# Will this change to a Trainium2 kernel pass its check?

The kernel runs 3 model parts in a row (ditxl, bertb, codegen350) on the 8 cores of one Trainium2 chip. It is written with Tile and Bass and kept as a source tree under src/, which a build step joins into one file. The check builds it, runs it in the instruction-level simulator with the race detector on, and compares the outputs with a reference. The source before the change passes.

## The change

~~~diff
--- a/src/bertb/layer.py
+++ b/src/bertb/layer.py
@@ -8,10 +8,10 @@
 PE = "S0 S1 S2 S3 T0 S4 T1 S5 T2 X0 T3 T4 T5 X1"
 DVE = "S0 S1 S2 T0 S3 T1 S4 T2 S5 T3 X0 T4 T5 X1"
 def run(c):
-    codegen.early_down(c)
     loads.vectors(c)
+    loads.down(c, 0)
     qkv.values_sp(c)
-    loads.late(c)
+    loads.down(c, 1)
     codegen.run(c)
     codegen.late(c)
     qkv.pool(c)
--- a/src/bertb/loads.py
+++ b/src/bertb/loads.py
@@ -3,8 +3,8 @@
 from src.bertb.config import MY_T
 from src.bertb.plan import VECTORS
 from src.ditxl.loads import LOADS as BEFORE
-PARTS = {"up": 6, "q": 2, "k": 2, "v": 2, "o": 2, "down": 6, "next_up": 2, "next_down": 2}
-NAMES = [n for w in ("up", "q", "k", "v", "o", "next_up", "next_down", *VECTORS, "down") for n in (names(w, PARTS[w]) if w in PARTS else [w])]
+PARTS = {"up": 6, "q": 2, "k": 2, "v": 2, "o": 2, "down": 6, "next_up": 2}
+NAMES = [n for w in ("up", "q", "k", "v", "o", "next_up", *VECTORS, "down") for n in (names(w, PARTS[w]) if w in PARTS else [w])]
 AT = {n: BEFORE + i for i, n in enumerate(NAMES)}
 LOADS = BEFORE + len(NAMES)
 KEYS = dict(zip(VECTORS, ("b_v", "b_o", "g_a", "b_a", "b_down", "g_m", "b_m")))
@@ -20,9 +20,10 @@
 def vectors(c):
     for n in VECTORS:
         issue(c, AT[n], c.a[n][:], c.x[f"bertb_{KEYS[n]}"][:].partition_broadcast(MY_T))
-def late(c):
-    c.sp.wait_ge(c.s.rx_k, PER_SEND)
-    issue_parts(c, AT, "down", PARTS["down"], c.a["bw_down"][:], c.x["bertb_w_down"][:, :].rearrange("(k p) c -> p k c", p=128))
+def down(c, i):
+    src = c.x["bertb_w_down"][:, :].rearrange("(k p) c -> p k c", p=128)
+    for n in range(3 * i, 3 * i + 3):
+        issue(c, AT[f"down.{n}"], c.a["bw_down"][:, 4 * n : 4 * n + 4], src[:, 4 * n : 4 * n + 4])
 def parts(weight):
     return [AT[n] for n in names(weight, PARTS[weight])]
 
--- a/src/bertb/qkv.py
+++ b/src/bertb/qkv.py
@@ -69,6 +69,7 @@
     g.tensor_tensor(a["bt"][:], a["bba"][:], a["bbd"][:], ALU.add)
     g.tensor_tensor(a["bx1"][:], a["dy"][0:MY_T, 0:D], a["bbo"][:], ALU.add).then_inc(s.b_pool, 1)
 def values_sp(c):
+    c.sp.wait_ge(c.s.rx_k, exchange.PER_SEND)
     c.sp.wait_ge(c.s.rx_v, exchange.PER_SHARED)
     c.sp.dma_start(out=c.a["bv_all"][:], in_=v_all(c)[:, :].rearrange("(s p) (h e) -> p s h e", p=128, h=HEADS)).then_inc(c.s.bv_in, 16)
 
--- a/src/codegen350/loads.py
+++ b/src/codegen350/loads.py
@@ -1,9 +1,9 @@
 from src.bertb.mlp import y_all
-from src.common.exchange import PER_SEND, PER_SHARED
+from src.common.exchange import PER_SHARED
 from src.common.stream import issue, issue_parts, names
 from src.bertb.loads import AT as EARLY, LOADS as BEFORE
 from src.codegen350.config import B, I, J
-NAMES = ["cos", "sin", "wq", "wk", "wv", "k0", "k1", "k2", "k3", "bd", "o0", "o1", "v0", "v1", "v2", "v3"]
+NAMES = ["cos", "sin", "wq", "wk", "wv", "k0", "k1", "k2", "k3", *names("down", 2), "bd", "o0", "o1", "v0", "v1", "v2", "v3"]
 AT = {n: BEFORE + i for i, n in enumerate(NAMES)}
 LOADS = BEFORE + len(NAMES)
 def cache(c, name, out, past):
@@ -13,9 +13,6 @@
 def early_up(c):
     c.sp.wait_ge(c.s.u_pe, 10)
     issue_parts(c, EARLY, "next_up", 2, c.a["cw_up"][:], c.x["codegen350_w_up"][:, :].rearrange("(k p) c -> p k c", p=128))
-def early_down(c):
-    c.sp.wait_ge(c.s.rx_rs2, PER_SEND)
-    issue_parts(c, EARLY, "next_down", 2, c.a["cw_down"][:], c.x["codegen350_w_down"][:, :].rearrange("(k p) c -> p k c", p=128))
 def run(c):
     a, x, s = c.a, c.x, c.s
     c.sp.wait_ge(s.bp_pe, 3)
@@ -24,10 +21,10 @@
     for i, n in enumerate("qkv"):
         issue(c, AT[f"w{n}"], a["cw"][:, i, :, :], x[f"codegen350_w_{n}"][:, :].rearrange("(k p) c -> p k c", p=128))
     cache(c, "k", a["ck"], x["codegen350_k_past"])
+    issue_parts(c, AT, "down", 2, a["cw_down"][:], x["codegen350_w_down"][:, :].rearrange("(k p) c -> p k c", p=128))
     issue(c, AT["bd"], a["cbd"][:], x["codegen350_b_down"][:].partition_broadcast(B))
 def late(c):
     c.sp.wait_ge(c.s.bd_pe, 1)
-    c.sp.wait_ge(c.s.rx_x3, PER_SEND)
     for i in (0, 1):
         src = c.x["codegen350_w_o"][:, :].rearrange("(h e) c -> e h c", h=2)
         issue(c, AT[f"o{i}"], c.a["cw_o"][64 * i : 64 * i + 64, :, :], src)
--- a/src/codegen350/mlp.py
+++ b/src/codegen350/mlp.py
@@ -2,7 +2,7 @@
 from src.bertb.loads import parts
 from src.common import exchange
 from src.common.blocks import by_tiles
-from src.common.stream import landed
+from src.common.stream import landed, names
 from src.codegen350.config import B, COL_UP, D, HM, KT
 from src.codegen350.loads import AT
 AF, ALU = mybir.ActivationFunctionType, mybir.AluOpType
@@ -29,8 +29,8 @@
         last = c.pool.tensor_tensor(c.a["cx"][:, lo:hi], c.a["crows"][:, src : src + hi - lo], c.a["cbd"][:, lo:hi], ALU.add)
     last.then_inc(c.s.cx_pool, 1)
 def down_pe(c):
-    for i in parts("next_down"):
-        c.pe.wait_ge(*landed(c, i))
+    for n in names("down", 2):
+        c.pe.wait_ge(*landed(c, AT[n]))
     c.pe.wait_ge(c.s.cu_act, 1)
     for n in (0, 1):
         for m in range(HM):
~~~

## Review

The diff moves the bertb and codegen350 down loads on the SP queue, drops waits on rx_rs2 and rx_x3, and moves the rx_k wait from loads.late into values_sp. Starting from the helper names issue, issue_parts and landed in the diff: where are they defined, and which streams use them across src/?

~~~text
$ grep -rnE 'def (issue|issue_parts|landed|names|order)|rx_rs2|rx_x3|rx_k\b|next_down|early_down|loads\.late|cw_down|bw_down' src
src/ditxl/mlp.py:64:    for i, rx in enumerate((c.s.rx_rs0, c.s.rx_rs1, c.s.rx_rs2)):
src/ditxl/mlp.py:88:    c.pe.wait_ge((c.s.rx_rs0, c.s.rx_rs1, c.s.rx_rs2)[i], exchange.PER_SEND)
src/schedule.py:17:    with section(c, "bertb", late=[(c.s.rx_x3, PER_SEND, "bxT3_all")]):
src/common/stream.py:1:def landed(c, i):
src/common/stream.py:3:def issue(c, i, out, src):
src/common/stream.py:8:def names(name, n):
src/common/stream.py:10:def issue_parts(c, at, name, n, out, src):
src/bertb/layer.py:11:    codegen.early_down(c)
src/bertb/layer.py:14:    loads.late(c)
src/bertb/mlp.py:35:    proj.two_chunks(c, lhsTs, [c.a["bw_down"][:, m, :] for m in range(HM)], OUT).then_inc(c.s.bd_pe, 1)
src/bertb/mlp.py:65:    exchange.gather(c, a["bxT3_all"][:], a["bxT3"][:], s.rx_x3)
src/bertb/mlp.py:67:    c.pool.wait_ge(c.s.rx_x3, exchange.PER_SEND)
src/bertb/attn.py:10:        c.pe.wait_ge(c.s.rx_k, exchange.PER_SEND)
src/bertb/plan.py:9:    "r6": [[("bw_down", (128, HM, D), BF)]],
src/bertb/loads.py:6:PARTS = {"up": 6, "q": 2, "k": 2, "v": 2, "o": 2, "down": 6, "next_up": 2, "next_down": 2}
src/bertb/loads.py:7:NAMES = [n for w in ("up", "q", "k", "v", "o", "next_up", "next_down", *VECTORS, "down") for n in (names(w, PARTS[w]) if w in PARTS else [w])]
src/bertb/loads.py:24:    c.sp.wait_ge(c.s.rx_k, PER_SEND)
src/bertb/loads.py:25:    issue_parts(c, AT, "down", PARTS["down"], c.a["bw_down"][:], c.x["bertb_w_down"][:, :].rearrange("(k p) c -> p k c", p=128))
src/bertb/qkv.py:61:    exchange.gather(c, a["bkT_all"][:], a["bkT"][:], s.rx_k)
src/codegen350/mlp.py:32:    for i in parts("next_down"):
src/codegen350/mlp.py:37:            c.pe.matmul(c.a.bank(PARTS[n])[0:B, :], c.a["chidT"][:, m, :], c.a["cw_down"][:, m, at(n)], start=m == 0, stop=False)
src/codegen350/plan.py:8:    "r5": [[("cw_up", (128, KT, 512), BF), ("cw_down", (128, HM, D), BF), ("cw_o", (128, 2, D), BF)]],
src/codegen350/loads.py:16:def early_down(c):
src/codegen350/loads.py:17:    c.sp.wait_ge(c.s.rx_rs2, PER_SEND)
src/codegen350/loads.py:18:    issue_parts(c, EARLY, "next_down", 2, c.a["cw_down"][:], c.x["codegen350_w_down"][:, :].rearrange("(k p) c -> p k c", p=128))
src/codegen350/loads.py:30:    c.sp.wait_ge(c.s.rx_x3, PER_SEND)
src/codegen350/qkv.py:13:    engine.wait_ge(c.s.rx_x3, PER_SEND)
~~~

The grep put issue, landed, names and issue_parts in src/common/stream.py at lines 1 to 10, and bw_down alone in region r6 of src/bertb/plan.py line 9, cw_down in r5. What semaphore does each load index use in stream.py, and does reuse of a semaphore depend on the load order?

~~~text
$ cat -n src/common/stream.py | sed -n '1,40p'
1	def landed(c, i):
2	    return c.ring[i % len(c.ring)], 16 * (i // len(c.ring) + 1)
3	def issue(c, i, out, src):
4	    r = len(c.ring)
5	    if i >= r:
6	        c.sp.wait_ge(c.ring[i % r], 16 * (i // r))
7	    c.sp.dma_start(out=out, in_=src).then_inc(c.ring[i % r], 16)
8	def names(name, n):
9	    return [f"{name}.{i}" for i in range(n)]
10	def issue_parts(c, at, name, n, out, src):
11	    step = out.shape[1] // n
12	    for i, part in enumerate(names(name, n)):
13	        cols = slice(step * i, step * i + step)
14	        issue(c, at[part], out[:, cols], src[:, cols])
~~~

stream.py lines 1 to 14 show index i uses ring slot i modulo the ring length and, before issue, waits for the previous use of that slot, so index order and issue order both matter. Following the regions r5 and r6 and the section call printed at src/schedule.py line 17: which tiles does each plan place in r5 and r6, and where are section, ring and regions defined?

~~~text
$ grep -rnE '"r[56]"|def section|ring\b|^(VECTORS|HM|HIDDEN|D|LATE|EARLY|KT)\b|late=|def (region|place|fit|after|order|free|alloc|enter|open|close)' src
src/ditxl/config.py:4:KT = D // 128
src/ditxl/plan.py:8:    "r5": [[("dw_up", (128, KT, HID), BF), ("dw_down", (128, 5, D), BF)]],
src/ditxl/plan.py:9:    "r6": [
src/schedule.py:17:    with section(c, "bertb", late=[(c.s.rx_x3, PER_SEND, "bxT3_all")]):
src/schedule.py:19:    with section(c, "codegen350", late=[(c.s.rx_y, PER_SHARED, "dy_dram"), (c.s.rx_y1, PER_SHARED, "by_dram")]):
src/common/arena.py:6:SIZES = {"const": 8192, "r1": 36864, "r2": 27648, "r3": 9216, "r4": 20736, "r5": 21888, "r6": 36864, "act": 30720, "kt": 20480}
src/common/stream.py:2:    return c.ring[i % len(c.ring)], 16 * (i // len(c.ring) + 1)
src/common/stream.py:4:    r = len(c.ring)
src/common/stream.py:6:        c.sp.wait_ge(c.ring[i % r], 16 * (i // r))
src/common/stream.py:7:    c.sp.dma_start(out=out, in_=src).then_inc(c.ring[i % r], 16)
src/common/order.py:7:def section(c, name, late=()):
src/common/order.py:31:        self.ring = [getattr(self.s, f"load{i}") for i in range(24)]
src/build.py:6:module's names by string (globals(), getattr on a module), assignments to another module's names.
src/build.py:181:    def place(name):
src/bertb/config.py:4:KT = D // 128
src/bertb/config.py:7:HM = 3072 // 128
src/bertb/plan.py:3:VECTORS = ("bbv", "bbo", "bga", "bba", "bbd", "bgm", "bbm")
src/bertb/plan.py:9:    "r6": [[("bw_down", (128, HM, D), BF)]],
src/codegen350/config.py:7:KT = D // 128
src/codegen350/config.py:9:HM = 4
src/codegen350/plan.py:8:    "r5": [[("cw_up", (128, KT, 512), BF), ("cw_down", (128, HM, D), BF), ("cw_o", (128, 2, D), BF)]],
src/codegen350/plan.py:9:    "r6": [[("cv", (128, I, 2, 256), BF)]],
~~~

The grep placed ditxl and bertb tiles in r6 (src/ditxl/plan.py line 9, src/bertb/plan.py line 9), ditxl weights and codegen350 weights in r5, section and a 24-slot ring in src/common/order.py. bertb HM is 3072 // 128, so six parts of 4 columns match. What does section order, and what does it reset between models?

~~~text
$ cat -n src/common/order.py | sed -n '1,70p'
1	from contextlib import contextmanager
2	def steps(c, order, table):
3	    for step in order.split():
4	        f = table[step[0]]
5	        f(c, int(step[1:])) if step[1:] else f(c)
6	@contextmanager
7	def section(c, name, late=()):
8	    done = {}
9	    c.a.used.clear()
10	    with c.tc.tile_critical(name=name, done=done):
11	        yield
12	        for n, engine in (("pe", c.pe), ("act", c.act), ("dve", c.dve), ("pool", c.pool)):
13	            engine.drain().then_inc(getattr(c.s, f"end_{name}_{n}"), 1)
14	        late = {n: (sem, count) for sem, count, n in late}
15	        used = [t[:] for n, t in c.a.used.items() if n not in late] + [c.a.psum[:]]
16	        for n in ("pe", "act", "dve", "pool"):
17	            done[getattr(c.s, f"end_{name}_{n}"), 1] = used
18	        for n, key in late.items():
19	            done[key] = [c.a.made[n][:]]
20	class Sems:
21	    def __init__(self, tc):
22	        self.__dict__["tc"] = tc
23	    def __getattr__(self, name):
24	        self.__dict__[name] = self.tc.alloc_semaphore(f"k_{name}", fresh=name.startswith("rx"))
25	        return self.__dict__[name]
26	class Ctx:
27	    def __init__(self, tc, arena, ins):
28	        self.tc, self.nc, self.a, self.x = tc, tc.nc, arena, ins
29	        self.pe, self.act, self.dve, self.pool, self.sp = tc.nc.tensor, tc.nc.scalar, tc.nc.vector, tc.nc.gpsimd, tc.nc.sync
30	        self.s = Sems(tc)
31	        self.ring = [getattr(self.s, f"load{i}") for i in range(24)]
~~~

The same grep also printed src/ditxl/plan.py lines 8 and 9 as the earlier holders of r5 and r6. Which ditxl tiles lie in r6 and at what offsets, given that down part n of bertb now lands there after vectors and, for parts 0 to 2, without the rx_k wait?

~~~text
$ cat -n src/ditxl/plan.py | sed -n '1,60p'
1	from src.common.arena import BF, F32
2	from src.ditxl.config import CHUNK, D, E, HID, KT, MY_E, MY_T, T
3	PLAN = {
4	    "r1": [[("dw_mod", (128, 6 * D), BF), ("dw_mod16", (16, 6 * D), BF)]],
5	    "r2": [[("dx", (128, 6, D), BF), ("dhT", (128, KT, T), BF)]],
6	    "r3": [[("dw_qkv", (128, KT, 3, MY_E), BF)]],
7	    "r4": [[("dw_o", (128, KT, D), BF)], [("drecv", (MY_T, 8, D), BF)]],
8	    "r5": [[("dw_up", (128, KT, HID), BF), ("dw_down", (128, 5, D), BF)]],
9	    "r6": [
10	        [("dqk", (72, 2, 2, T), BF), ("dv", (128, 6, 2, E + 1), BF), ("dpT", (128, 2, 6, T), BF), ("dp", (128, 4, T), BF)],
11	        [("dh2_all", (128, 8, KT * MY_T), BF), ("dhidT", (128, 5, T), BF), ("dsend", (128, 6, D), BF)],
12	    ],
13	    "kt": [[("dgap", (128, 2304), BF),
14	            ("dgate2", (MY_T, D), F32), ("dgate5", (MY_T, D), F32), ("dx1", (MY_T, D), F32)]],
15	    "act": [[
16	        ("dy", (MY_T, D), BF),
17	        ("dcond", (128, 2), BF), ("dtanh", (128, 2), F32), ("dsilu", (128, 2), BF),
18	        ("dmod_part", (128, 54), F32), ("dmod_all", (128, 8, 18), F32), ("dmod_all2", (128, 8, 36), F32), ("dmod", (128, 54), F32), ("dmod_b", (128, 54), BF),
19	        ("dst", (128, 6, 18), F32), ("dmv", (128, 6, 2), F32), ("drstd", (128, 6), F32), ("dnb", (128, 6), F32), ("dbq", (72, 2), F32),
20	        ("dnmax", (128, 12), F32), ("drinv", (MY_T, 16), F32), ("dbv", (128, MY_E), BF),
21	        ("dx_own", (MY_T, D), BF), ("dbo", (1, D), BF), ("dbd", (MY_T, D), BF),
22	        ("dxn2", (MY_T, D), BF), ("dmix", (MY_T, 8, MY_E), BF), ("dmix_all", (MY_T, 8, MY_E), BF),
23	        ("dmixT", (128, KT * MY_T), BF), ("dh2T", (128, KT * MY_T), BF),
24	        ("dtmp", (MY_T, CHUNK), F32),
25	    ]],
26	}
~~~

order.py lines 12 to 19 register, per section, an end drain of pe, act, dve and pool as done for the used tiles; SP has no drain. ditxl/plan.py line 11 lays dh2_all, dhidT, dsend in r6. Those lines gave no byte offsets. Hazard one: down parts 0 to 2 overwrite dh2_all or dhidT while ditxl's PE still reads. Which PE reads end when, in src/ditxl/mlp.py printed at line 64?

~~~text
$ cat -n src/ditxl/mlp.py | sed -n '28,100p'
28	            for k in range(3 * piece, 3 * piece + 3):
29	                for n in range(8):
30	                    product(n, k)
31	    for n in range(10):
32	        if n >= 8:
33	            c.pe.wait_ge(c.s.u_act, n - 7)
34	        for k in range(6 if n < 8 else 0, KT):
35	            last = product(n, k)
36	        last.then_inc(c.s.u_pe, 1)
37	def up_act(c):
38	    for n in range(10):
39	        m, half = divmod(n, 2)
40	        c.act.wait_ge(c.s.u_pe, n + 1)
41	        ps = c.a.bank(n % 8)[0 : HT[m], 0:CHUNK].rearrange("p (r c t) -> p r c t", r=4, c=6)
42	        out = c.a["dhidT"][0 : HT[m], m, :].rearrange("p (c r t) -> p r c t", c=6, r=8)[:, 4 * half : 4 * half + 4]
43	        bias = c.a["cols"][0 : HT[m], COL_UP + m : COL_UP + m + 1]
44	        c.act.activation(out, ps, AF.Gelu_apprx_tanh, bias=bias).then_inc(c.s.u_act, 1)
45	def down_pe(c, i):
46	    if i == 0:
47	        for n in (*names("w_down", 2), "w_down64"):
48	            c.pe.wait_ge(*landed(c, AT[n]))
49	        c.pe.wait_ge(c.s.u_act, 10)
50	        c.pe.wait_ge(c.s.d_pool, 2)
51	    for q in range(6 * i, 6 * i + 6):
52	        if q >= 6:
53	            c.pe.wait_ge(c.s.d_act if q % 2 else c.s.d_dve, q // 2 - 2)
54	        for m in range(5):
55	            hid = c.a["dhidT"][:, m, 128 * (q % 6) : 128 * (q % 6) + 128]
56	            last = c.pe.matmul(c.a.bank(DOWN[q % 6])[:, 0:CHUNK], hid, c.a["dw_down"][:, m, at(ORDER[i])], start=m == 0, stop=m == 4)
57	        last.then_inc(c.s.d_pe, 1)
58	def down_out(c, i, odd):
59	    for q in range(6 * i + odd, 6 * i + 6, 2):
60	        (c.act if odd else c.dve).wait_ge(c.s.d_pe, q + 1)
61	        out, ps = c.a["dsend"][:, q % 6, at(ORDER[i])], c.a.bank(DOWN[q % 6])[:, 0:CHUNK]
62	        (c.act.copy if odd else c.dve.tensor_copy)(out, ps).then_inc(c.s.d_act if odd else c.s.d_dve, 1)
63	def down_send(c):
64	    for i, rx in enumerate((c.s.rx_rs0, c.s.rx_rs1, c.s.rx_rs2)):
65	        c.pool.wait_ge(c.s.d_dve, 3 * i + 3)
66	        c.pool.wait_ge(c.s.d_act, 3 * i + 3)
67	        exchange.send(c, c.a["drecv"][:, :, at(ORDER[i])], c.a["dsend"][:, :, at(ORDER[i])], rx, rearrange="R (S p) t f -> S (p t) R f")
68	def pad(c):
69	    c.pool.drain()
70	    c.pool.memset(c.a["dw_down"][64:128, 4, :], 0.0).then_inc(c.s.d_pool, 1)
71	    c.pool.wait_ge(c.s.v_pe, 4)
72	    c.pool.memset(c.a["dhidT"][64:128, 4, :], 0.0).then_inc(c.s.d_pool, 1)
73	    c.pool.drain()
74	def residual(c):
75	    c.pool.wait_ge(*landed(c, AT["bd"]))
76	    c.pool.wait_ge(c.s.p_dve, 5)
77	    c.pool.wait_ge(c.s.g_act, 6)
78	    c.pool.tensor_tensor(c.a["dgate2"][:], c.a["dgate5"][:], c.a["dbd"][:], ALU.mult)
79	    c.pool.drain()
80	    c.pool.tensor_tensor(c.a["dx1"][:], c.a["dx1"][:], c.a["dgate2"][:], ALU.add).then_inc(c.s.f_pool, 1)
81	def wait_pe(c):
82	    c.pe.wait_ge(c.s.d_dve, 9)
83	    c.pe.wait_ge(c.s.d_act, 9)
84	    warm(c, 10, c.a["dw_down"][:, 0, 0:512], bank=DOWN[0])
85	def sum_pe(c, i):
86	    if i == 2:
87	        c.pe.wait_ge(c.s.f_dve, 1)
88	    c.pe.wait_ge((c.s.rx_rs0, c.s.rx_rs1, c.s.rx_rs2)[i], exchange.PER_SEND)
89	    for r in range(8):
90	        last = c.pe.matmul(c.a.bank(SUM[i])[0:MY_T, 0:CHUNK], c.a["id_b"][0:MY_T, 0:MY_T], c.a["drecv"][:, r, at(ORDER[i])], start=r == 0, stop=r == 7)
91	    last.then_inc(c.s.f_pe, 1)
92	def sum_dve(c, i):
93	    if i == 0:
94	        c.dve.wait_ge(c.s.f_pool, 1)
95	    c.dve.wait_ge(c.s.f_pe, i + 1)
96	    cols = at(ORDER[i])
97	    c.dve.tensor_tensor(c.a["dtmp"][:], c.a.bank(SUM[i])[0:MY_T, 0:CHUNK], c.a["dgate5"][:, cols], ALU.mult)
98	    c.dve.drain()
99	    c.dve.tensor_tensor(c.a["dy"][:, cols], c.a["dtmp"][:], c.a["dx1"][:, cols], ALU.add).then_inc(c.s.f_dve, 1)
100	    c.dve.drain()
~~~

mlp.py line 67 starts the dsend sends with the rx semaphores; PE reads dhidT (lines 55 and 56) until d_pe 18; by lines 59 and 60 the last ACT copy waits for 18 and the last DVE copy for 17. Hazard two: the seven vectors lost the rx_rs2 wait. From VECTORS in the diff, printed at bertb/plan.py line 3: in which region and slot do the vectors lie, and beside what?

~~~text
$ cat -n src/bertb/plan.py | sed -n '1,45p'
1	from src.common.arena import BF, F32
2	from src.bertb.config import D, E, HEADS, HM, KT, MY_T
3	VECTORS = ("bbv", "bbo", "bga", "bba", "bbd", "bgm", "bbm")
4	PLAN = {
5	    "r1": [[("bw_up", (128, KT, HM * 128), BF)]],
6	    "r2": [[("bw_qkv", (128, 3, KT, D), BF)]],
7	    "r3": [[("bw_o", (128, KT, D), BF)]],
8	    "r4": [[("bxT3_all", (128, 8, KT * MY_T), BF)]],
9	    "r6": [[("bw_down", (128, HM, D), BF)]],
10	    "kt": [[
11	        ("bkT_all", (128, 8, KT * MY_T), BF), ("bv_all", (128, 3, HEADS, E + 1), BF),
12	        ("bp", (128, 6, 384), BF), ("bpT", (128, 6, 384), BF), ("bmix", (MY_T, D), BF),
13	    ]],
14	    "act": [[
15	        ("dy_stays", (128, 1152), BF),
16	        ("bxT", (128, KT * MY_T), BF), ("bqT", (128, KT, 64), BF), ("bkT", (128, KT * MY_T), BF), ("bv", (MY_T, HEADS, E + 1), BF),
17	        ("bnmax", (128, 6), F32), ("brinv", (MY_T, HEADS), F32), ("bmixT", (128, KT * MY_T), BF),
18	        ("bx1", (MY_T, D), F32), ("bt", (MY_T, D), F32), ("bxn", (MY_T, D), BF), ("bx1T", (128, KT * MY_T), BF), ("bhidT", (128, HM * MY_T), BF),
19	        ("bst", (MY_T, 24), F32), ("bmv", (MY_T, 2), F32), ("brstd", (MY_T, 1), F32),
20	        *((n, (MY_T, D), BF) for n in VECTORS),
21	        ("by", (MY_T, D), BF), ("bxT3", (128, KT * MY_T), BF),
22	    ]],
23	}
~~~

The vectors lie in act, not r6, behind bhidT and brstd, so they can overlap late ditxl act tiles such as dh2T and dtmp (ditxl/plan.py lines 23 and 24). bw_down is the whole of r6. The section line in src/schedule.py was printed by the first grep: in what order do the ditxl and bertb sections run, and is the SP code of bertb inside its own section?

~~~text
$ cat -n src/schedule.py | sed -n '1,30p'
1	from src.bertb import layer as bertb
2	from src.bertb.plan import PLAN as BERTB
3	from src.codegen350 import layer as codegen350
4	from src.codegen350.plan import PLAN as CODEGEN350
5	from src.common import consts
6	from src.common.arena import Arena
7	from src.common.exchange import PER_SEND, PER_SHARED
8	from src.common.order import Ctx, section
9	from src.ditxl import layer as ditxl
10	from src.ditxl.plan import PLAN as DITXL
11	def program(tc, ins, outs):
12	    nc = tc.nc
13	    a = Arena(nc, [consts.PLAN, DITXL, BERTB, CODEGEN350])
14	    c = Ctx(tc, a, ins)
15	    with section(c, "ditxl"):
16	        ditxl.run(c)
17	    with section(c, "bertb", late=[(c.s.rx_x3, PER_SEND, "bxT3_all")]):
18	        bertb.run(c)
19	    with section(c, "codegen350", late=[(c.s.rx_y, PER_SHARED, "dy_dram"), (c.s.rx_y1, PER_SHARED, "by_dram")]):
20	        codegen350.run(c)
21	    y, by_owner = outs[0], a.made["dy_dram"][:, :].rearrange("(r h i) d -> h r i d", r=8, h=2)
22	    with tc.If(nc.sync.partition_id() == 0):
23	        for half, lo in ((0, 384), (1, 0)):
24	            nc.sync.dma_start(out=y[lo : lo + 384, :].rearrange("(r i) d -> r i d", i=48), in_=by_owner[half])
25	        nc.sync.dma_start(out=outs[1][:, :], in_=a.made["by_dram"][:, :])
26	    nc.sync.dma_start(out=outs[2][:, :], in_=a["cy"][:])
~~~

schedule.py lines 15 to 18 run ditxl and bertb as consecutive sections, the first without late entries, so order.py lines 12 to 17 put all its used tiles behind four engine drains. Whether SP observes them at the start of bertb is not in those lines. From tile_critical and done at order.py line 10: what do the libraries say about waits on entry, per engine or per tile?

~~~text
$ grep -rnE 'tile_critical|done=|critical.*(entry|enter|wait|barrier)|fresh' lib/concourse
(library or docs, not printed)
~~~

The grep pointed to lib/concourse/tile_rust.pyi, tile_critical at line 849. The read there asks whether a body starts on every engine, SP included, only after the done semaphores of earlier bodies for overlapping tiles.

~~~text
$ cat -n lib/concourse/tile_rust.pyi | sed -n '847,926p'
(library or docs, not printed)
~~~

Lines 849 to 855 of tile_rust.pyi give a signature with done but no statement of entry waits; line 847 names a data-dependence wait without text. The hazard of early loads thus remains open. Taking tile_critical and done from order.py line 10: which docs lines say what entry into a body waits for, per engine?

~~~text
$ grep -rnE 'tile_critical.*(wait|done|start|engine|body)|done=|critical (body|section|block)' docs
(library or docs, not printed)
~~~

The docs grep pointed to 02-tile.md lines 118 to 160. Line 135 says a section's engines wait at entry, a wait that done= takes away by the same line; line 522 sets a body without done apart from one with it. How does a done body start: do its engines, SP included, wait for the earlier keys of overlapping memory at entry or per instruction? Open: whether dsend's outgoing reads stay clear of parts 0 to 2.

~~~text
$ cat -n docs/trainium-docs/programming-models/02-tile.md | sed -n '116,166p'
(library or docs, not printed)
~~~

02-tile.md lines 153 and 154 answer the question for a body with done=: Tile holds each of its instructions until what came before on that instruction's own tensors is over. At the body's edges this includes aliases, that is tensors which alloc_sbuf_tensor_at put on shared bytes under different names. If the arena places its tiles so, down parts and vectors wait for ditxl's end keys. Offsets from the plans keep parts 0 to 2 below dsend. Arena placement code, senders' rx_k order and the rest of codegen350/loads.py stay unread. What does the check return?

## Verdict

1. Change: rx_rs2 no longer precedes the vectors; bertb down parts 0 to 2 precede rx_k; codegen down follows k3; cw_o and v loads lose rx_x3.
2. r6 against ditxl: parts 0 to 2 cover 3 x 4 x 768 x 2 = 18432 bytes, over dh2_all and part of dhidT. PE reads dhidT (ditxl/mlp.py 55-56). order.py 12-17 registers four end drains. If the arena places the tiles with alloc_sbuf_tensor_at under different names, Tile makes the loads wait for them at the edge of the done= body (02-tile.md 153-154).
3. Outgoing dsend: the lines read show no wait for its transfers ahead of the end drains. With plan order, dsend starts at 8x9x96x2 + 5x768x2 = 21504, above 18432. Parts 3 to 5 stay behind rx_k, now in values_sp. That rx_k proves peers' receipt is likely; its sender order was not read.
4. Vectors can overlap dh2T and dtmp. The PE end drain follows sum_pe's rx_rs2 wait (mlp.py 88), so for the vectors that overlap dh2T or dtmp the removed wait returns transitively.
5. Ring: stream.py 4-7 waits for i-24. Offsets from bertb's start: codegen down 38 and 39 reuse next_up 14 and 15, issued earlier; index order matches the diff's issue order. No wait cycle follows.
6. r5: cw_down and cw_o alias dw_down, covered as in step 2. cv over bw_down has bd_pe, incremented after the down products (bertb/mlp.py 35).
7. Open: arena placement code and the unread rest of codegen350/loads.py; both weigh little. The heaviest risk, step 3, likely comes out safe.

Forecast: passes.

## The check

~~~text
tile_stack_ditxl_bertb_codegen350.py: 37 modules, 1668 lines
Relative error of output 0 in the simulator: 2.482e-03
Relative error of output 1 in the simulator: 4.500e-03
Relative error of output 2 in the simulator: 6.049e-03
1 passed
~~~

## What the pass rests on

The check passed, which does not show why parts 3 to 5 are safe over dsend. The diff names exchange.PER_SEND and mlp.py line 67 calls exchange.send; order.py line 7 lies in src/common, where schedule.py line 7 imports exchange. Does send or gather wait on local completion, and what do PER_SEND and PER_SHARED count?

~~~text
$ cat -n src/common/exchange.py | sed -n '1,60p'
1	PER_SEND = 16
2	PER_SHARED = 32
3	def send(c, out, src, rx, **how):
4	    return c.pool.remote_dma_broadcast_einops(out, src, rx, c.s.tx, **how)
5	def gather(c, out, src, rx):
6	    return send(c, out, src, rx, repeat="R p f -> S p R f")
7	def all_to_all(c, out, src, rx):
8	    return send(c, out, src, rx, rearrange="R p S f -> S p R f")
9	def gather_rows(c, out, src, rx):
10	    return send(c, out, src, rx, repeat="R p f -> S (R p) f")
~~~

exchange.py lines 1 to 10 show PER_SEND 16, PER_SHARED 32 and a send with semaphore s.tx and no wait inside. What the counts stand for those lines do not show. The diff's values_sp sits in src/bertb/qkv.py, where line 61 gathers k: what do SP's two waits in values_sp follow, and does pool wait on tx there?

~~~text
$ cat -n src/bertb/qkv.py | sed -n '40,80p'
40	    turned(0, 2)
41	def dve(c):
42	    a, s, v = c.a, c.s, c.dve
43	    v.wait_ge(s.bq_pe, 1)
44	    v.tensor_copy(a["bxT"][:], a.bank16(0)[:, 0 : KT * MY_T]).then_inc(s.bq_dve, 1)
45	    v.wait_ge(s.bq_pe, 2)
46	    v.tensor_tensor(tiles(a["bkT"][:]), tiles(a.bank(1)[:, 0 : KT * MY_T]), columns(c, COL_K, KT), ALU.add).then_inc(s.bq_dve, 1)
47	    v.wait_ge(*landed(c, AT["bbv"]))
48	    for n in (0, 1):
49	        v.wait_ge(s.bq_pe, 3 + n)
50	        at = slice(CHUNK * n, CHUNK * n + CHUNK)
51	        ps, bias = (t.rearrange("p (h e) -> p h e", e=E) for t in (a.bank(3 + n)[0:MY_T, 0:CHUNK], a["bbv"][:, at]))
52	        v.tensor_tensor(a["bv"][:, 6 * n : 6 * n + 6, 0:E], ps, bias, ALU.add).then_inc(s.bq_dve, 1)
53	    v.wait_ge(s.bq_pe, 5)
54	    v.wait_ge(s.b_pool, 1)
55	    v.scalar_tensor_tensor(a["bqT"][:, :, 0:MY_T], tiles(a.bank(2)[:, 0 : KT * MY_T]), SCALE, columns(c, COL_Q, KT), op0=ALU.mult, op1=ALU.add).then_inc(s.bq_dve, 1)
56	def pool(c):
57	    a, s, g = c.a, c.s, c.pool
58	    g.memset(a["bqT"][:], 0.0)
59	    g.memset(a["bv"][:, :, E : E + 1], 1.0).then_inc(s.b_pool, 1)
60	    g.wait_ge(s.bq_dve, 2)
61	    exchange.gather(c, a["bkT_all"][:], a["bkT"][:], s.rx_k)
62	    g.wait_ge(s.bq_dve, 4)
63	    g.wait_ge(s.b_pool, 1)
64	    exchange.gather_rows(c, v_all(c)[:, :], a["bv"][:].rearrange("p h e -> p (h e)"), s.rx_v)
65	def residual(c):
66	    a, g, s = c.a, c.pool, c.s
67	    for n in ("bbo", "bga", "bba", "bbd"):
68	        g.wait_ge(*landed(c, AT[n]))
69	    g.tensor_tensor(a["bt"][:], a["bba"][:], a["bbd"][:], ALU.add)
70	    g.tensor_tensor(a["bx1"][:], a["dy"][0:MY_T, 0:D], a["bbo"][:], ALU.add).then_inc(s.b_pool, 1)
71	def values_sp(c):
72	    c.sp.wait_ge(c.s.rx_k, exchange.PER_SEND)
73	    c.sp.wait_ge(c.s.rx_v, exchange.PER_SHARED)
74	    c.sp.dma_start(out=c.a["bv_all"][:], in_=v_all(c)[:, :].rearrange("(s p) (h e) -> p s h e", p=128, h=HEADS)).then_inc(c.s.bv_in, 16)
~~~

The question on pool and tx goes to the whole tree: exchange.py line 4 passes c.s.tx to each send. Which lines in src/ name tx, rx_v or values_sp, and does any of them wait on tx before the bertb down loads?

~~~text
$ grep -rnE '\btx\b|rx_v\b|values_sp|loads\.down|PER_SHARED' src
src/ditxl/layer.py:38:    c.pool.wait_ge(c.s.tx, SENDS * c.pool.remote_dma_broadcast_local_sem_inc)
src/schedule.py:7:from src.common.exchange import PER_SEND, PER_SHARED
src/schedule.py:19:    with section(c, "codegen350", late=[(c.s.rx_y, PER_SHARED, "dy_dram"), (c.s.rx_y1, PER_SHARED, "by_dram")]):
src/common/exchange.py:2:PER_SHARED = 32
src/common/exchange.py:4:    return c.pool.remote_dma_broadcast_einops(out, src, rx, c.s.tx, **how)
src/bertb/layer.py:12:    loads.down(c, 0)
src/bertb/layer.py:13:    qkv.values_sp(c)
src/bertb/layer.py:14:    loads.down(c, 1)
src/bertb/layer.py:23:    c.pool.wait_ge(c.s.tx, SENDS * c.pool.remote_dma_broadcast_local_sem_inc)
src/bertb/qkv.py:64:    exchange.gather_rows(c, v_all(c)[:, :], a["bv"][:].rearrange("p h e -> p (h e)"), s.rx_v)
src/bertb/qkv.py:71:def values_sp(c):
src/bertb/qkv.py:73:    c.sp.wait_ge(c.s.rx_v, exchange.PER_SHARED)
src/codegen350/layer.py:15:    c.pool.wait_ge(c.s.tx, SENDS * c.pool.remote_dma_broadcast_local_sem_inc)
src/codegen350/loads.py:2:from src.common.exchange import PER_SHARED
src/codegen350/loads.py:33:    c.sp.wait_ge(c.s.rx_y1, PER_SHARED)
~~~

The two questions are answered: qkv.py 60 to 64 show pool gathers k with rx_k and then v with rx_v, the semaphores of SP's waits in lines 72 and 73; ditxl/layer.py line 38 has pool wait on tx. The change's other loss, rx_x3 in late, leaves bd_pe as the explicit wait in late before cv, which shares r6 with bw_down. In codegen350/loads.py, what else stands between run's bp_pe wait and the v loads?

~~~text
$ cat -n src/codegen350/loads.py | sed -n '1,45p'
1	from src.bertb.mlp import y_all
2	from src.common.exchange import PER_SHARED
3	from src.common.stream import issue, issue_parts, names
4	from src.bertb.loads import AT as EARLY, LOADS as BEFORE
5	from src.codegen350.config import B, I, J
6	NAMES = ["cos", "sin", "wq", "wk", "wv", "k0", "k1", "k2", "k3", *names("down", 2), "bd", "o0", "o1", "v0", "v1", "v2", "v3"]
7	AT = {n: BEFORE + i for i, n in enumerate(NAMES)}
8	LOADS = BEFORE + len(NAMES)
9	def cache(c, name, out, past):
10	    for j in range(J):
11	        src = past[I * j : I * j + I].rearrange("b h (p s) e -> p (b h) (s e)", s=4)
12	        issue(c, AT[f"{name}{j}"], out[32 * j : 32 * j + 32].rearrange("p i h f -> p (i h) f"), src)
13	def early_up(c):
14	    c.sp.wait_ge(c.s.u_pe, 10)
15	    issue_parts(c, EARLY, "next_up", 2, c.a["cw_up"][:], c.x["codegen350_w_up"][:, :].rearrange("(k p) c -> p k c", p=128))
16	def run(c):
17	    a, x, s = c.a, c.x, c.s
18	    c.sp.wait_ge(s.bp_pe, 3)
19	    for n in ("cos", "sin"):
20	        issue(c, AT[n], a[f"c{n}"][:], x[f"codegen350_{n}"][0, :].partition_broadcast(128))
21	    for i, n in enumerate("qkv"):
22	        issue(c, AT[f"w{n}"], a["cw"][:, i, :, :], x[f"codegen350_w_{n}"][:, :].rearrange("(k p) c -> p k c", p=128))
23	    cache(c, "k", a["ck"], x["codegen350_k_past"])
24	    issue_parts(c, AT, "down", 2, a["cw_down"][:], x["codegen350_w_down"][:, :].rearrange("(k p) c -> p k c", p=128))
25	    issue(c, AT["bd"], a["cbd"][:], x["codegen350_b_down"][:].partition_broadcast(B))
26	def late(c):
27	    c.sp.wait_ge(c.s.bd_pe, 1)
28	    for i in (0, 1):
29	        src = c.x["codegen350_w_o"][:, :].rearrange("(h e) c -> e h c", h=2)
30	        issue(c, AT[f"o{i}"], c.a["cw_o"][64 * i : 64 * i + 64, :, :], src)
31	    cache(c, "v", c.a["cv"], c.x["codegen350_v_past"])
32	def rows(c):
33	    c.sp.wait_ge(c.s.rx_y1, PER_SHARED)
34	    c.sp.dma_start(out=c.a["crows"][:], in_=y_all(c)[288:384, :]).then_inc(c.s.cx_in, 16)
~~~

Those lines show run's bp_pe wait, then eleven transfers before bd, then line 27's bd_pe wait, o0, o1 and the v loads. Ring waits for v0 to v3 reach indices 19 to 22, vectors, and not bertb's down at 23 to 28. With rx_x3 gone, does the run fail once bd_pe is also gone?

After the change dropped rx_x3, the bd_pe wait in late is the remaining explicit wait there that keeps the v loads into cv behind the end of bertb's down products. cv and bw_down share r6, and Tile adds no waits between instructions of one section. Without bd_pe, no printed wait puts SP's write of cv after the bw_down transfers or PE's reads of bw_down: v0 to v3 wait in the ring for the slots of vectors. The race detector should likely report a write to r6 against those accesses.

~~~diff
--- a/src/codegen350/loads.py
+++ b/src/codegen350/loads.py
@@ -24,7 +24,6 @@
     issue_parts(c, AT, "down", 2, a["cw_down"][:], x["codegen350_w_down"][:, :].rearrange("(k p) c -> p k c", p=128))
     issue(c, AT["bd"], a["cbd"][:], x["codegen350_b_down"][:].partition_broadcast(B))
 def late(c):
-    c.sp.wait_ge(c.s.bd_pe, 1)
     for i in (0, 1):
         src = c.x["codegen350_w_o"][:, :].rearrange("(h e) c -> e h c", h=2)
         issue(c, AT[f"o{i}"], c.a["cw_o"][64 * i : 64 * i + 64, :, :], src)
~~~

A data race, likely a RaceCondition in the simulator between a v load into cv and either the bertb down load or PE's reads of bw_down; a read reported as potentially conflicting with cv is the second possibility.

~~~text
tile_stack_ditxl_bertb_codegen350.py: 37 modules, 1667 lines
E   concourse.bass_interp.WorkerRaceCondition: Worker process crashed during simulation: 1 (exit code 1), 2 (exit code 1), 3 (exit code 1), 4 (exit code 1), 5 (exit code 1), 6 (exit code 1), 7 (exit code 1), 8 (exit code 1)
E   Worker 1 raised bass_rust.RaceCondition: Single-core race (core 0)
E   WRITE(timed_kernel/cv_1744) without proper synchronization with prior op READ(timed_kernel/bw_down_1691) which is PE instruction #1173, but this WRITE is only synchronized with PE instructions through #980. The current op is SDMA packets on HWDGE queue of SP (qSPDynamicHW) engines 0,1,2,3,4,5,6,7,8,9,10,11,12,13,14,15 (#86 on engine 0).
E   Prior Instruction I-2256 :  PE Matmult out=[dt.float32@psum_set+3072:[[4096, 48], [1, 384]]] in=[dt.bfloat16@timed_kernel/bw_down_1691_set+11520:[[18432, 128], [1, 384]], dt.bfloat16@timed_kernel/bhidT_2225_set+720:[[1152, 128], [1, 48]]] start_tensor_calc=False stop_tensor_calc=False tile_size=(128, 64) tile_position=(0, 0)  layer=timed_kernel
E   Current Instruction I-1746 :  SP DMACopy wait:S[k_load13]>=48 out=[dt.bfloat16@timed_kernel/cv_1744_set:[[12288, 32], [256, 48], [1, 256]]] in=[dt.bfloat16@codegen350_v_past_set:[[256, 32], [8192, 48], [1, 256]]] queue=qSPDynamicHW mode=Copy oob_is_err=True cce_op=AluOpType.bypass single_packet=False ant_dge_precooked=True  update:S[k_load13]+=16 layer=timed_kernel
E   Prior READ AP: PhysicalAccessPattern(ap=[[18432, 128], [1, 384]], offset=11520, dtype=dt.bfloat16, dynamic_ap_info=None, memref='timed_kernel/bw_down_1691', memsetref='timed_kernel/bw_down_1691_set', shape_register=None, bass_ap=None)
E   Current WRITE AP: PhysicalAccessPattern(ap=[[12288, 32], [256, 48], [1, 256]], offset=0, dtype=dt.bfloat16, dynamic_ap_info=None, memref='timed_kernel/cv_1744', memsetref='timed_kernel/cv_1744_set', shape_register=None, bass_ap=None)
E   Shadow view of prior READ:1166
E   Shadow view of current WRITE:1871
E   Prior Instruction Traceback:
E     File "test_sim_stack_ditxl_bertb_codegen350.py", line 1161, in test_tile_stack_ditxl_bertb_codegen350
E       _rtest()
E     File "test_sim_stack_ditxl_bertb_codegen350.py", line 867, in test_tile_stack_ditxl_bertb_codegen350
E       _ret = tile_stack_ditxl_bertb_codegen350_kernel(tc, ins, outs)
E     File "src/main.py:7, in tile_stack_ditxl_bertb_codegen350_kernel
E       schedule__program(tc, ins, outs)
E     File "src/schedule.py:18, in schedule__program
E       bertb_layer__run(c)
E     File "src/bertb/layer.py:30, in bertb_layer__run
E       bertb_mlp__down_pe(c)
E     File "src/bertb/mlp.py:35, in bertb_mlp__down_pe
E       bertb_proj__two_chunks(c, lhsTs, [c.a["bw_down"][:, m, :] for m in range(bertb_config__HM)], bertb_mlp__OUT).then_inc(c.s.bd_pe, 1)
E     File "src/bertb/proj.py:17, in bertb_proj__two_chunks
E       last = c.pe.matmul(c.a.bank(bank)[rows, 0:bertb_config__CHUNK], l, r[:, bertb_proj__at(n)], start=k == 0, stop=k == n_k - 1)
E   Current Instruction Traceback:
E     File "test_sim_stack_ditxl_bertb_codegen350.py", line 1161, in test_tile_stack_ditxl_bertb_codegen350
E       _rtest()
E     File "test_sim_stack_ditxl_bertb_codegen350.py", line 867, in test_tile_stack_ditxl_bertb_codegen350
E       _ret = tile_stack_ditxl_bertb_codegen350_kernel(tc, ins, outs)
E     File "src/main.py:7, in tile_stack_ditxl_bertb_codegen350_kernel
E       schedule__program(tc, ins, outs)
E     File "src/schedule.py:18, in schedule__program
E       bertb_layer__run(c)
E     File "src/bertb/layer.py:16, in bertb_layer__run
E       codegen350_loads__late(c)
E     File "src/codegen350/loads.py:30, in codegen350_loads__late
E       codegen350_loads__cache(c, "v", c.a["cv"], c.x["codegen350_v_past"])
E     File "src/codegen350/loads.py:12, in codegen350_loads__cache
E       common_stream__issue(c, codegen350_loads__AT[f"{name}{j}"], out[32 * j : 32 * j + 32].rearrange("p i h f -> p (i h) f"), src)
E     File "src/common/stream.py:7, in common_stream__issue
E       c.sp.dma_start(out=out, in_=src).then_inc(c.ring[i % r], 16)
E   caused by RuntimeError: in instruction I-1746: OpDebugInfo(OpDebugInfoData { op_name: None, tensorizer_id: None, filename: Some("tile_stack_ditxl_bertb_codegen350.py"), lineno: Some(313), bass_funcname: Some("common_stream__issue"), kernel_name: Some("test_tile_stack_ditxl_bertb_codegen350:timed_kernel"), 
E   (The other workers' errors are in this exception's `raised`, and on stderr.)
1 failed
~~~

## Why

In codegen350/loads.py, late holds SP at bd_pe before the v loads into cv, which shares r6 with bw_down; PE raises bd_pe after bertb's down products (bertb/mlp.py line 35). With this wait and without rx_x3 in late, the changed kernel passed. With bd_pe removed from late too, the check gave a RaceCondition: a v load's write to cv was not synchronized with a PE Matmult's read of bw_down. No run isolates what keeps bertb's down loads clear of ditxl's use of r6, nor the effect of the moved rx_k wait, of the vectors without rx_rs2 or of codegen350's moved down loads.

In these runs, the v loads into cv passed behind late's bd_pe wait, with rx_x3 there or without it, and raced with PE's read of bw_down when late held neither wait.

Read before the verdict: src/common/stream.py:1-40, src/common/order.py:1-70, src/ditxl/plan.py:1-60, src/ditxl/mlp.py:28-100, src/bertb/plan.py:1-45, src/schedule.py:1-30, lib/concourse/tile_rust.pyi:847-926, docs/trainium-docs/programming-models/02-tile.md:116-166.
